# Will this change to a Trainium2 kernel pass its check?

The kernel runs 3 model parts in a row (gptneo, yuan, nllbd) on the 8 cores of one Trainium2 chip. It is written with Tile and Bass and kept as a source tree under src/, which a build step joins into one file. The check builds it, runs it in the instruction-level simulator with the race detector on, and compares the outputs with a reference. The source before the change passes.

## The change

~~~diff
--- a/src/common/exchange.py
+++ b/src/common/exchange.py
@@ -3,7 +3,8 @@
 def gather(k, out, src, sem):
     k.pool.remote_dma_broadcast_einops(out, src, k.sem[sem], k.sem["sent"], repeat="R p c -> S p R c")
 def gather_rows(k, out, src, sem):
-    k.pool.remote_dma_broadcast_einops(out, src, k.sem[sem], k.sem["sent"], repeat="R (j t) c -> S (R j) t c", sizes={"t": 8})
-def scatter(k, out, src, sem):
-    k.pool.remote_dma_broadcast_einops(out, src, k.sem[sem], k.sem["sent"], rearrange="R p S c -> S p R c")
+    pattern = "R (j t) c -> S (R j) t c"
+    k.pool.remote_dma_broadcast_einops(out, src, k.sem[sem], k.sem["sent"], repeat=pattern, sizes={"t": 8})
+def scatter(k, out, src, sem, sent="sent"):
+    k.pool.remote_dma_broadcast_einops(out, src, k.sem[sem], k.sem[sent], rearrange="R p S c -> S p R c")
 
--- a/src/gptneo/down.py
+++ b/src/gptneo/down.py
@@ -21,5 +21,5 @@
         evac.copy(k, engine, out, k.psum["down1"][n][:, :]).then_inc(done, 1)
     k.pool.wait_ge(sem["down_act"], 2)
     k.pool.wait_ge(sem["down_dve"], 2)
-    exchange.scatter(k, at["parts"][:, :, :], at["part"][:, :, :], "got_parts")
+    exchange.scatter(k, at["parts"][:, :, :], at["part"][:, :, :], "got_parts", "sent_part")
 
--- a/src/gptneo/plan.py
+++ b/src/gptneo/plan.py
@@ -3,6 +3,7 @@
     "n1_dve", "n1_pe", "n1_act",
     "up_pe", "up_act",
     "down_pe", "down_act", "down_dve",
+    "sent_part",
     "sum_pe", "sum_act", "sum_dve",
     "got_parts", "got_y0t", "got_y0",
 )
--- a/src/schedule.py
+++ b/src/schedule.py
@@ -16,9 +16,9 @@
     keys_values = yuan_load.keys(k) + yuan_load.values(k)
     w_qk = [(*pair, None) for c in range(2) for pair in yuan_load.projection(k, c)]
     stream.feed(k, 0, load.up(k) + load.down(k))
-    stream.feed(k, yuan.KEY_LOADS[0], keys_values[:12], ahead=4)
+    stream.feed(k, yuan.KEY_LOADS, keys_values[:16], ahead=4)
     stream.feed(k, yuan.W_LOADS, w_qk, ahead=4)
-    stream.feed(k, yuan.KEY_LOADS[12], keys_values[12:])
+    stream.feed(k, yuan.VALUE_LOADS, keys_values[16:])
     stream.feed(k, nllbd.ATT_LOADS, [load for i in range(3) for load in nllbd_load.projection(k, i)])
     consts.make(k)
     k.act.wait_ge(k.sem["boot"], consts.BOOT)
@@ -34,10 +34,10 @@
     stream.batch(k, "w_v", yuan_load.projection(k, 2), k.act)
     vectors.emit(k)
     nllbd_vectors.emit(k)
-    for n in range(yuan.EARLY[0]):
+    for n in range(yuan.EARLY):
         keys.emit(k, n)
     finish.emit(k)
-    for n in range(yuan.EARLY[0], yuan.EARLY[1]):
+    for n in range(yuan.EARLY, 32):
         keys.emit(k, n)
 def yuan_layer(k):
     project.emit(k)
@@ -46,11 +46,7 @@
     consts.causal(k, nllbd.NEG)
     stream.batch(k, "w_o", yuan_load.w_o(k), k.pool)
     exchange.gather(k, k.at["y0_all"][:, :, :], k.at["y0"][:, :], "got_y0")
-    first = yuan.EARLY[1]
-    for n in range(32):
-        if first + n < 32:
-            keys.emit(k, first + n)
-        scores.emit(k, n)
+    scores.emit(k)
     soft.emit(k)
     values.emit(k)
     output.emit(k)
@@ -85,7 +81,7 @@
     )
     pe.warm(k, 8)
     k.dve.nop().then_inc(sem["att_done"], 1)
-    k.pool.wait_ge(sem["sent"], 8 * exchange.SENT)
+    k.pool.wait_ge(sem["sent"], 7 * exchange.SENT)
     k.pool.nop().then_inc(sem["att_sent"], 1)
 def mlp_half(k):
     at, sem = k.at, k.sem
@@ -100,14 +96,14 @@
     k.sp.wait_ge(sem["got_y2"], exchange.ALL)
     k.sp.clobber_nop([k.sp.lower_ap(at["y2_all"][:, :, :])])
     k.sp.nop().then_inc(sem["y2_here"], 1)
-    k.pool.wait_ge(sem["sent"], 11 * exchange.SENT)
+    k.pool.wait_ge(sem["sent"], 10 * exchange.SENT)
     k.pool.nop().then_inc(sem["mlp_done"], 1)
 def run(k):
     with k.tc.tile_critical(name="gptneo_yuan", no_gpsimd_drain=True):
         gptneo_layer(k)
         yuan_layer(k)
         pe.warm(k, 10)
-        k.pool.wait_ge(k.sem["sent"], 5 * exchange.SENT)
+        k.pool.wait_ge(k.sem["sent"], 4 * exchange.SENT)
         for name in ("y0", "y1"):
             k.sp.wait_ge(k.sem["got_" + name], exchange.ALL)
             k.sp.clobber_nop([k.sp.lower_ap(k.at[name + "_all"][:, :, :])])
--- a/src/yuan/config.py
+++ b/src/yuan/config.py
@@ -2,9 +2,9 @@
 WIDTH, HEADS, DEPTH, PAST = 2048, 2, 128, 128
 COLS = WIDTH // 8
 EPS, SCALE = 1e-06, 0.088388348
-EARLY = 14, 24
-KEY_LOADS = (*range(END_LOADS, END_LOADS + 12), *range(END_LOADS + 16, END_LOADS + 20))
-W_LOADS = END_LOADS + 12
+EARLY = 14
+KEY_LOADS = END_LOADS
+W_LOADS = END_LOADS + 16
 VALUE_LOADS = END_LOADS + 20
 LAST_LOADS = END_LOADS + 36
 EIGHT = ("core_a", "core_b", "hbm")
--- a/src/yuan/keys.py
+++ b/src/yuan/keys.py
@@ -1,8 +1,8 @@
-from src.common import evac, pe
+from src.common import evac, exchange, pe
 from src.common.names import LOAD, RING
 from src.yuan import config
 def emit(k, n):
-    at, sem, i, bank = k.at, k.sem, config.KEY_LOADS[n // 2], k.bf16("keys", n % 4)
+    at, sem, i, bank = k.at, k.sem, config.KEY_LOADS + n // 2, k.bf16("keys", n % 4)
     k.pe.wait_ge(sem[f"ring{i % RING}"], LOAD * (i // RING + 1))
     if n >= 4:
         k.pe.wait_ge(sem["kt_dve" if n % 2 else "kt_act"], n // 2 - 1)
@@ -11,6 +11,8 @@
     out = at["kt"][:, n, :].rearrange("p (c r s) -> p c r s", c=8, r=8)
     tile = bank.rearrange("p (r c s) -> p c r s", c=8, r=8)
     engine, done = ((k.act, sem["kt_act"]), (k.dve, sem["kt_dve"]))[n % 2]
+    if n in (27, 28):
+        engine.wait_ge(sem["sent_part"], exchange.SENT)
     engine.wait_ge(sem["kt_pe"], n + 1)
     evac.copy(k, engine, out, tile).then_inc(done, 1)
 
--- a/src/yuan/scores.py
+++ b/src/yuan/scores.py
@@ -1,18 +1,18 @@
 from src.yuan import rotate
-def emit(k, n):
+def emit(k):
     at, sem = k.at, k.sem
-    if n == 0:
-        k.pe.wait_ge(sem["rot_dve"], rotate.SPREAD)
-        k.pe.wait_ge(sem["qkv_act"], 1)
-    k.pe.wait_ge(sem["kt_dve" if n % 2 else "kt_act"], n // 2 + 1)
+    k.pe.wait_ge(sem["rot_dve"], rotate.SPREAD)
+    k.pe.wait_ge(sem["qkv_act"], 1)
+    k.pe.wait_ge(sem["kt_act"], 16)
+    k.pe.wait_ge(sem["kt_dve"], 16)
     for h in range(2):
-        for f in range(4):
-            c = 2 * f + h
-            mm = k.pe.matmul(
-                k.psum["scores"][h][32 * f : 32 * f + 32, 0:128],
-                at["spread"][:, 4 * h + f, n * 32 : n * 32 + 32], at["kt"][:, n, c * 128 : c * 128 + 128],
-                start=n == 0, stop=n == 31, tile_position=(0, 32 * f),
-            )
-        if n == 31:
-            mm.then_inc(sem["sc_pe"], 1)
+        for n in range(32):
+            for f in range(4):
+                c = 2 * f + h
+                mm = k.pe.matmul(
+                    k.psum["scores"][h][32 * f : 32 * f + 32, 0:128],
+                    at["spread"][:, 4 * h + f, n * 32 : n * 32 + 32], at["kt"][:, n, c * 128 : c * 128 + 128],
+                    start=n == 0, stop=n == 31, tile_position=(0, 32 * f),
+                )
+        mm.then_inc(sem["sc_pe"], 1)
 
~~~

## Review

The diff moves the wait of the scatter in src/gptneo/down.py from "sent" to "sent_part" and lets keys 27 and 28 wait for it. Which tiles of src/ are named kt, part, parts or sent, where are they placed, and who waits on "sent"?

~~~text
$ grep -rnE '"kt"|"part"|"parts"|"sent"|"sent_part"|exchange\.(scatter|gather|SENT)|KEY_LOADS|VALUE_LOADS|W_LOADS|EARLY' src
src/gptneo/down.py:19:        out = at["part"][:, 2 * n : 2 * n + 2, :].rearrange("p a c -> p (a c)")
src/gptneo/down.py:24:    exchange.scatter(k, at["parts"][:, :, :], at["part"][:, :, :], "got_parts")
src/gptneo/finish.py:11:        mm = k.pe.matmul(acc, at["perm"][:, :], at["parts"][:, r, :], start=False, stop=r == 7)
src/gptneo/finish.py:34:    exchange.gather(k, at["msgs0"][:, :, :], at["msg0"][:, :], "got_y0t")
src/nllbd/mlp.py:40:    exchange.scatter(k, at["parts3"][:, :, :], at["part3"][:, :, :], "got_parts3")
src/nllbd/merge.py:27:    exchange.gather(k, at[f"all_x{u + 2}"][:, :, :], msg[:, :], f"got_x{u + 2}")
src/nllbd/finish.py:14:    exchange.gather(k, at["y2_all"][:, :, :], at["y2"][:, :], "got_y2")
src/nllbd/attend.py:44:    exchange.gather_rows(k, mixes, mixt, arrived)
src/schedule.py:19:    stream.feed(k, yuan.KEY_LOADS[0], keys_values[:12], ahead=4)
src/schedule.py:20:    stream.feed(k, yuan.W_LOADS, w_qk, ahead=4)
src/schedule.py:21:    stream.feed(k, yuan.KEY_LOADS[12], keys_values[12:])
src/schedule.py:37:    for n in range(yuan.EARLY[0]):
src/schedule.py:40:    for n in range(yuan.EARLY[0], yuan.EARLY[1]):
src/schedule.py:48:    exchange.gather(k, k.at["y0_all"][:, :, :], k.at["y0"][:, :], "got_y0")
src/schedule.py:49:    first = yuan.EARLY[1]
src/schedule.py:88:    k.pool.wait_ge(sem["sent"], 8 * exchange.SENT)
src/schedule.py:103:    k.pool.wait_ge(sem["sent"], 11 * exchange.SENT)
src/schedule.py:110:        k.pool.wait_ge(k.sem["sent"], 5 * exchange.SENT)
src/common/arena.py:14:        ("part", [128, 8, 256], BF16), ("parts", [128, 8, 256], BF16), ("b_up", [1, 1024], BF16),
src/common/arena.py:18:    (B, 65536, (("kt", [128, 32, 1024], BF16),)),
src/common/semaphores.py:7:    "sent",
src/common/exchange.py:4:    k.pool.remote_dma_broadcast_einops(out, src, k.sem[sem], k.sem["sent"], repeat="R p c -> S p R c")
src/common/exchange.py:6:    k.pool.remote_dma_broadcast_einops(out, src, k.sem[sem], k.sem["sent"], repeat="R (j t) c -> S (R j) t c", sizes={"t": 8})
src/common/exchange.py:8:    k.pool.remote_dma_broadcast_einops(out, src, k.sem[sem], k.sem["sent"], rearrange="R p S c -> S p R c")
src/yuan/config.py:5:EARLY = 14, 24
src/yuan/config.py:6:KEY_LOADS = (*range(END_LOADS, END_LOADS + 12), *range(END_LOADS + 16, END_LOADS + 20))
src/yuan/config.py:7:W_LOADS = END_LOADS + 12
src/yuan/config.py:8:VALUE_LOADS = END_LOADS + 20
src/yuan/output.py:6:    exchange.gather(k, at["mixes"][:, :, :], at["mixt"][:, :], "got_mix")
src/yuan/output.py:26:    exchange.gather(k, flat[0].rearrange("p (r c) -> p r c", r=8), flat[1], "got_y1")
src/yuan/values.py:9:        i = config.VALUE_LOADS + g // 2
src/yuan/project.py:20:            i = config.W_LOADS + 2 * c + t // 8
src/yuan/scores.py:13:                at["spread"][:, 4 * h + f, n * 32 : n * 32 + 32], at["kt"][:, n, c * 128 : c * 128 + 128],
src/yuan/keys.py:5:    at, sem, i, bank = k.at, k.sem, config.KEY_LOADS[n // 2], k.bf16("keys", n % 4)
src/yuan/keys.py:11:    out = at["kt"][:, n, :].rearrange("p (c r s) -> p c r s", c=8, r=8)
~~~

The grep placed "part", "parts" and "kt" in src/common/arena.py lines 14 and 18, listed the waits on "sent" in src/schedule.py lines 88, 103 and 110, and showed the scatters in down.py and nllbd/mlp.py. Hazards so far: kt over part or parts, and the counts of "sent". Which bytes does each region of the arena hold, and who else lies under kt?

~~~text
$ cat -n src/common/arena.py | sed -n '1,70p'
1	from math import prod
2	from src.common.names import BF16, F32
3	BASE, END = 16512, 229344
4	A = BASE
5	B = A + 65536
6	D = B + 65536
7	E = D + 24576
8	LANES = (
9	    (A, 65536, (("w_up", [128, 16, 1024], BF16), ("w_down", [128, 8, 2048], BF16))),
10	    (B, 2048, (("gb3", [6, 1024], BF16),)),
11	    (B + 32768, 1024, (("gb_rows", [32, 128], BF16), ("x_own", [128, 256], BF16))),
12	    (B + 40960, 24576, (
13	        ("x", [128, 2048], BF16), ("h", [128, 2048], BF16), ("ht", [128, 16, 128], BF16), ("hidt", [128, 8, 128], BF16),
14	        ("part", [128, 8, 256], BF16), ("parts", [128, 8, 256], BF16), ("b_up", [1, 1024], BF16),
15	    )),
16	    (B + 40960, 512, (("y0sq", [128, 256], BF16),)),
17	    (A, 65536, (("kv", [128, 32, 1024], BF16),)),
18	    (B, 65536, (("kt", [128, 32, 1024], BF16),)),
19	    (D, 24576, (("w_qkv", [128, 3, 8, 512], BF16),)),
20	    (E, 8192, tuple((f"turn{i}", [128, 256], F32) for i in (1, 2, 3, 4))),
21	    (E, 8192, (
22	        ("p0", [128, 128], F32), ("p1", [128, 128], F32), ("pn", [128, 256], BF16), ("pt", [128, 256], BF16),
23	        ("pd", [128, 8, 256], BF16),
24	    )),
25	    (E, 8192, (("y1_all", [128, 16, 70], F32),)),
26	    (E + 8192, 16384, (("spread", [128, 8, 1024], BF16),)),
27	    (D, 24576, (("pick", [8, 8, 128], BF16), ("causal", [128, 128], BF16))),
28	    (E + 8192, 16384, (
29	        ("mixes3", [128, 8, 128], BF16), ("mixesc", [128, 8, 128], BF16), ("parts3", [128, 8, 128], BF16),
30	        ("all_x2", [128, 8, 70], F32), ("all_x3", [128, 8, 70], F32), ("y2_all", [128, 8, 128], BF16),
31	    )),
32	    (B, 65536, (
33	        ("w_att", [128, 4, 8, 128], BF16), ("w_o3", [128, 8, 128], BF16), ("w_co3", [128, 8, 128], BF16),
34	        ("w_up3", [128, 8, 512], BF16), ("w_down3", [128, 4, 1024], BF16),
35	    )),
36	    (A, 65536, (
37	        ("mem", [128, 3, 1024], BF16), ("memt", [128, 8, 384], BF16), ("w_ck", [128, 8, 128], BF16),
38	        ("w_cv", [128, 8, 128], BF16), ("h3", [128, 1024], BF16), ("ht3", [128, 8, 128], BF16), ("mv3", [128, 2], F32),
39	        ("rstd3", [128, 1], F32), ("qkt", [128, 256], BF16), ("qct", [128, 128], BF16), ("v3", [128, 128], BF16),
40	        ("p3", [128, 2, 384], BF16), ("inv3", [128, 2, 128], BF16), ("pt3", [128, 2, 384], BF16),
41	        ("shift3", [128, 2], F32), ("tot3", [128, 2], F32), ("mixt3", [128, 128], BF16), ("mixtc", [128, 128], BF16),
42	        ("own_x2", [128, 128], F32), ("msg_x2", [128, 70], F32), ("msg_x3", [128, 70], F32),
43	        ("own_x3", [128, 128], F32), ("x_own3", [128, 64], F32), ("hidt3", [128, 512], BF16),
44	        ("part3", [128, 8, 128], BF16), ("y2", [128, 128], BF16),
45	    )),
46	    (E + 24576, END - E - 24576, (
47	        ("ident", [128, 128], BF16), ("perm", [128, 128], BF16), ("unperm", [128, 128], BF16), ("ones", [1, 128], BF16),
48	        ("mhalf", [128, 1], F32), ("spare", [128, 1], F32), ("own8", [128, 8], F32),
49	        ("gb", [128, 32], F32), ("b_down", [1, 256], BF16), ("g_next", [1, 256], BF16), ("g_next32", [128, 2], F32),
50	        ("stats", [128, 4, 6], F32), ("mv", [128, 2], F32), ("rstd", [128, 1], F32), ("y0", [128, 256], BF16),
51	        ("msg0", [128, 129], F32), ("msgs0", [128, 8, 129], F32), ("y0_all", [128, 8, 256], BF16),
52	        ("w_o", [128, 16, 256], BF16), ("turns", [1, 192], BF16), ("cos", [128, 128], F32), ("sin", [128, 64], F32),
53	        ("ms", [128, 1], F32), ("rs", [128, 1], F32), ("rsq", [128, 1], F32), ("q16", [128, 256], BF16),
54	        ("v16", [128, 256], BF16), ("s_new", [128, 2], F32), ("p_new", [128, 2], F32), ("shift", [128, 2], F32),
55	        ("sum", [128, 2], F32), ("tot", [128, 2], F32), ("diag0", [128, 128], BF16), ("diag1", [128, 128], BF16),
56	        ("mixt", [128, 256], BF16), ("mixes", [128, 8, 256], BF16), ("y1", [128, 2, 70], F32),
57	        ("gb3f", [128, 6, 8], F32), ("own3t", [128, 6], F32), ("up3t", [128, 4], F32), ("kct", [128, 384], BF16),
58	        ("vc", [128, 384], BF16), ("own3", [6, 128], BF16), ("cols3", [3, 128], BF16), ("up3", [4, 128], BF16),
59	    )),
60	)
61	def spots():
62	    out = {}
63	    for base, room, tensors in LANES:
64	        at = base
65	        for name, shape, dtype in tensors:
66	            out[name] = (at, shape, dtype)
67	            at += -(-prod(shape[1:]) * (4 if dtype == F32 else 2) // 32) * 32
68	        assert at <= base + room, (tensors[0][0], at - base, room)
69	    return out
70	def place(nc, name, offset, shape, dtype):
~~~

With B as base, part starts after x, h, ht and hidt, at 40960 + 3*4096 + 2048 = 55296, which is kt row 27 of 2048 bytes; part covers rows 27 and 28, parts 29 and 30, b_up 31, ht 24 and 25, hidt 26. Open: readers of those tiles, y0sq, the "sent" counts, the ring of loads and PSUM banks. In which order does src/schedule.py emit keys, finish, projections and loads?

~~~text
$ cat -n src/schedule.py | sed -n '1,64p'
1	from src.common import bias, consts, exchange, pe, stream
2	from src.common.names import ACT, BF16, DVE
3	from src.gptneo import down, finish, load, norm, up
4	from src.nllbd import attend, memory, merge, mlp, plan, project as nllbd_project
5	from src.nllbd import config as nllbd
6	from src.nllbd import finish as nllbd_finish
7	from src.nllbd import load as nllbd_load
8	from src.nllbd import norm as nllbd_norm
9	from src.nllbd import vectors as nllbd_vectors
10	from src.yuan import keys, output, project, rotate, scores, soft, values, vectors
11	from src.yuan import config as yuan
12	from src.yuan import load as yuan_load
13	def gptneo_layer(k):
14	    stream.batch(k, "rows", load.rows(k), k.act)
15	    stream.batch(k, "small", load.small(k), k.act)
16	    keys_values = yuan_load.keys(k) + yuan_load.values(k)
17	    w_qk = [(*pair, None) for c in range(2) for pair in yuan_load.projection(k, c)]
18	    stream.feed(k, 0, load.up(k) + load.down(k))
19	    stream.feed(k, yuan.KEY_LOADS[0], keys_values[:12], ahead=4)
20	    stream.feed(k, yuan.W_LOADS, w_qk, ahead=4)
21	    stream.feed(k, yuan.KEY_LOADS[12], keys_values[12:])
22	    stream.feed(k, nllbd.ATT_LOADS, [load for i in range(3) for load in nllbd_load.projection(k, i)])
23	    consts.make(k)
24	    k.act.wait_ge(k.sem["boot"], consts.BOOT)
25	    consts.table(k, ACT.Gelu_apprx_tanh)
26	    norm.emit(k)
27	    stream.batch(k, "cos", yuan_load.small(k), k.pool)
28	    stream.batch(k, "small3", nllbd_load.small(k), k.pool)
29	    load.own_columns(k)
30	    consts.later(k)
31	    up.emit(k)
32	    consts.table(k, ACT.Exp)
33	    down.emit(k)
34	    stream.batch(k, "w_v", yuan_load.projection(k, 2), k.act)
35	    vectors.emit(k)
36	    nllbd_vectors.emit(k)
37	    for n in range(yuan.EARLY[0]):
38	        keys.emit(k, n)
39	    finish.emit(k)
40	    for n in range(yuan.EARLY[0], yuan.EARLY[1]):
41	        keys.emit(k, n)
42	def yuan_layer(k):
43	    project.emit(k)
44	    rotate.emit(k)
45	    bias.make(k)
46	    consts.causal(k, nllbd.NEG)
47	    stream.batch(k, "w_o", yuan_load.w_o(k), k.pool)
48	    exchange.gather(k, k.at["y0_all"][:, :, :], k.at["y0"][:, :], "got_y0")
49	    first = yuan.EARLY[1]
50	    for n in range(32):
51	        if first + n < 32:
52	            keys.emit(k, first + n)
53	        scores.emit(k, n)
54	    soft.emit(k)
55	    values.emit(k)
56	    output.emit(k)
57	def attention(k):
58	    at, sem = k.at, k.sem
59	    stream.feed(k, nllbd.ATT_LOADS + 3, nllbd_load.attention(k))
60	    nllbd_load.own_columns(k)
61	    k.pe.wait_ge(sem["causal"], 2)
62	    nllbd_norm.emit(k, 0, at["y1_all"], "got_y1")
63	    nllbd_project.own(k)
64	    k.pe.wait_ge(sem["proj_act"], 2)
~~~

The arena put parts in kt rows 29 and 30, which the diff leaves without any wait of their own, and the grep showed a read of parts in src/gptneo/finish.py line 11. Which engines read and write in src/gptneo/finish.py, and in what order do they wait on got_parts and each other?

~~~text
$ cat -n src/gptneo/finish.py | sed -n '1,60p'
1	from src.common import exchange
2	from src.common.names import ACT, BF16, OP
3	def emit(k):
4	    at, sem = k.at, k.sem
5	    acc = k.psum["y0"][0][:, 0:256]
6	    k.pe.wait_ge(sem["x_own"], 16)
7	    k.pe.matmul(acc, at["perm"][:, :], at["x_own"][:, :], start=True, stop=False)
8	    k.pe.matmul(acc, at["ones"][:, :], at["b_down"][:, :], start=False, stop=False)
9	    k.pe.wait_ge(sem["got_parts"], exchange.ALL)
10	    for r in range(8):
11	        mm = k.pe.matmul(acc, at["perm"][:, :], at["parts"][:, r, :], start=False, stop=r == 7)
12	    mm.then_inc(sem["sum_pe"], 1)
13	    k.dve.wait_ge(sem["sum_pe"], 1)
14	    k.dve.tensor_copy(at["y0"][:, :], acc).then_inc(sem["sum_dve"], 1)
15	    k.act.wait_ge(sem["sum_dve"], 1)
16	    k.act.activation(
17	        at["y0sq"][:, :], at["y0"][:, :], ACT.Square, accum_out=at["msg0"][:, 128:129]
18	    ).then_inc(sem["sum_act"], 1)
19	    k.pe.wait_ge(sem["sum_dve"], 1)
20	    k.pe.wait_ge(sem["vec_dve"], 3)
21	    for i in range(2):
22	        k.pe.transpose(
23	            k.bf16("y0t")[:, i * 128 : i * 128 + 128], at["y0"][:, i::2], at["ident"][:, :]
24	        ).then_inc(sem["sum_pe"], 1)
25	    k.dve.wait_ge(sem["vec_dve"], 3)
26	    k.dve.wait_ge(sem["sum_pe"], 3)
27	    for i in range(2):
28	        k.dve.tensor_scalar(
29	            at["msg0"][:, i * 64 : i * 64 + 64].bitcast(BF16), k.bf16("y0t")[:, i * 128 : i * 128 + 128],
30	            at["g_next32"][:, i : i + 1], None, op0=OP.mult,
31	        ).then_inc(sem["sum_dve"], 1)
32	    k.pool.wait_ge(sem["sum_act"], 1)
33	    k.pool.wait_ge(sem["sum_dve"], 3)
34	    exchange.gather(k, at["msgs0"][:, :, :], at["msg0"][:, :], "got_y0t")
~~~

finish.py orders parts: DVE waits sum_pe 1 (line 13) and ACT waits sum_dve 1 (line 15) before keys 14 and up, so rows 29 and 30 follow their PE reads. Open: the ring, now fed sixteen key loads (two keys each, by n // 2), then W_LOADS, PSUM banks and part. Where are feed, ahead and the RING, LOAD and END_LOADS counts of the diff set and used?

~~~text
$ grep -rnE 'def feed|ahead|RING|END_LOADS|ATT_LOADS|LAST_LOADS|kt_pe|kt_act|kt_dve|SENT\b|ALL =|"keys"|"proj"|"scores"' src
src/gptneo/down.py:2:from src.common.names import LOAD, RING
src/gptneo/down.py:8:        k.pe.wait_ge(sem[f"ring{i % RING}"], LOAD * (i // RING + 1))
src/gptneo/config.py:8:END_LOADS = 17
src/gptneo/up.py:1:from src.common.names import ACT, LOAD, RING
src/gptneo/up.py:8:        k.pe.wait_ge(sem[f"ring{i % RING}"], LOAD * (i // RING + 1))
src/gptneo/load.py:3:SMALL = 3
src/nllbd/config.py:1:from src.yuan.config import LAST_LOADS
src/nllbd/config.py:5:ATT_LOADS = LAST_LOADS
src/nllbd/config.py:6:MEM_LOADS = LAST_LOADS + 4
src/nllbd/config.py:7:O_LOADS = LAST_LOADS + 7, LAST_LOADS + 8
src/nllbd/config.py:8:UP_LOADS = LAST_LOADS + 9
src/nllbd/config.py:9:DOWN_LOADS = LAST_LOADS + 11
src/nllbd/mlp.py:2:from src.common.names import LOAD, RING
src/nllbd/mlp.py:7:        k.pe.wait_ge(sem[f"ring{i % RING}"], LOAD * (i // RING + 1))
src/nllbd/mlp.py:26:        k.pe.wait_ge(sem[f"ring{i % RING}"], LOAD * (i // RING + 1))
src/nllbd/project.py:2:from src.common.names import LOAD, RING
src/nllbd/project.py:6:    for i in range(config.ATT_LOADS, config.ATT_LOADS + 3):
src/nllbd/project.py:7:        k.pe.wait_ge(sem[f"ring{i % RING}"], LOAD * (i // RING + 1))
src/nllbd/project.py:12:            mm = k.pe.matmul(k.psum["proj"][c][:, 0:128], lhst, rhs, start=n == 0, stop=n == 7)
src/nllbd/project.py:15:    q, kt, v = (bank[:, 0:128] for bank in k.psum["proj"])
src/nllbd/project.py:23:    at, sem, i = k.at, k.sem, config.ATT_LOADS + 3
src/nllbd/project.py:24:    k.pe.wait_ge(sem[f"ring{i % RING}"], LOAD * (i // RING + 1))
src/nllbd/project.py:27:        mm = k.pe.matmul(k.psum["proj"][0][:, 0:128], at["w_att"][:, 3, t, :], at["ht3"][:, t, :], start=n == 0, stop=n == 7)
src/nllbd/project.py:30:    q = k.psum["proj"][0][:, 0:128]
src/nllbd/merge.py:2:from src.common.names import ACT, BF16, LOAD, OP, RING
src/nllbd/merge.py:12:    k.pe.wait_ge(sem[f"ring{i % RING}"], LOAD * (i // RING + 1))
src/nllbd/memory.py:2:from src.common.names import LOAD, RING
src/nllbd/memory.py:7:        k.pe.wait_ge(sem[f"ring{i % RING}"], LOAD * (i // RING + 1))
src/nllbd/load.py:11:SMALL = 16
src/schedule.py:19:    stream.feed(k, yuan.KEY_LOADS[0], keys_values[:12], ahead=4)
src/schedule.py:20:    stream.feed(k, yuan.W_LOADS, w_qk, ahead=4)
src/schedule.py:22:    stream.feed(k, nllbd.ATT_LOADS, [load for i in range(3) for load in nllbd_load.projection(k, i)])
src/schedule.py:59:    stream.feed(k, nllbd.ATT_LOADS + 3, nllbd_load.attention(k))
src/schedule.py:88:    k.pool.wait_ge(sem["sent"], 8 * exchange.SENT)
src/schedule.py:103:    k.pool.wait_ge(sem["sent"], 11 * exchange.SENT)
src/schedule.py:110:        k.pool.wait_ge(k.sem["sent"], 5 * exchange.SENT)
src/common/banks.py:10:    "keys": (4, 5, 6, 7),
src/common/banks.py:13:    "scores": (0, 1),
src/common/banks.py:17:    "proj": (0, 1, 2),
src/common/semaphores.py:1:from src.common.names import RING
(71 lines in all)
~~~

The grep showed ring waits by index modulo RING, END_LOADS at 17 and banks 4 to 7 for keys, but its list stopped before stream.py, exchange.py and keys.py. Does feed in src/common/stream.py hold a load back until an earlier one is done?

~~~text
$ cat -n src/common/stream.py | sed -n '1,60p'
1	from src.common.names import LOAD, RING
2	def feed(k, first, loads, ahead=6):
3	    for i, (dst, src, gate) in enumerate(loads, first):
4	        if gate:
5	            k.sp.wait_ge(k.sem[gate[0]], gate[1])
6	        if i >= ahead:
7	            k.sp.wait_ge(k.sem[f"ring{(i - ahead) % RING}"], LOAD * ((i - ahead) // RING + 1))
8	        k.sp.dma_start(dst, src).then_inc(k.sem[f"ring{i % RING}"], LOAD)
9	def batch(k, sem, loads, engine):
10	    for dst, src in loads:
11	        engine.dma_start(dst, src).then_inc(k.sem[sem], 16)
~~~

The banks of keys were shown as 4 to 7 in src/common/banks.py, and the diff moves keys 24 to 31 ahead of project.emit. What names share banks 4 to 7 there?

~~~text
$ grep -rnE '^.*(\(|: |= ).*' src/common/banks.py
1:PLAN = {
2:    "gain1": (4,),
3:    "turn1": (0, 1, 2, 3),
4:    "hid1": (4, 5),
5:    "down1": (0, 1, 2, 3),
6:    "turns": (2,),
7:    "columns": (3,),
8:    "y0": (0,),
9:    "y0t": (1,),
10:    "keys": (4, 5, 6, 7),
11:    "qkv": (3, 0, 1),
12:    "qt": (2,),
13:    "scores": (0, 1),
14:    "mix": (2,),
15:    "y1": (3,),
16:    "turn3": (6, 7),
17:    "proj": (0, 1, 2),
18:    "scores_own": (3, 0),
19:    "weights": (6, 7),
20:    "mix3": (1,),
21:    "mem": (6, 7),
22:    "merge": (4,),
23:    "mem_keys": (2,),
24:    "mem_values": (0,),
25:    "scores_mem": (3, 2),
26:    "hid3": (0, 1),
27:    "down3": (2, 3),
28:    "y2": (6,),
29:    "awake": (5,),
~~~

Keys 27 and 28 wait for sent_part to reach exchange.SENT, a value that no printed line has shown, and the diff takes the scatter away from "sent". What are SENT and ALL in src/common/exchange.py?

~~~text
$ cat -n src/common/exchange.py | sed -n '1,10p'
1	ALL = 16
2	SENT = 16
3	def gather(k, out, src, sem):
4	    k.pool.remote_dma_broadcast_einops(out, src, k.sem[sem], k.sem["sent"], repeat="R p c -> S p R c")
5	def gather_rows(k, out, src, sem):
6	    k.pool.remote_dma_broadcast_einops(out, src, k.sem[sem], k.sem["sent"], repeat="R (j t) c -> S (R j) t c", sizes={"t": 8})
7	def scatter(k, out, src, sem):
8	    k.pool.remote_dma_broadcast_einops(out, src, k.sem[sem], k.sem["sent"], rearrange="R p S c -> S p R c")
~~~

stream.py lines 6 and 7 hold load i behind i-ahead, exchange.py gives SENT 16, and banks.py gives 4 to 7 to keys and 3, 0, 1 to qkv. Open: scores.py now finishes half h 0 wholly before half 1, so its first sc_pe increment comes with kt still to be read. Who waits on sc_pe or gates a load by it, kt_pe or down_pe, and who reads ht, hidt and b_up?

~~~text
$ grep -rnE 'sc_pe|kt_pe|"down_pe"|"ht"|"hidt"|"b_up"|"up_pe"|"gb3"|"y0sq"|RING =|"kv"|got_parts"|rot_pe' src
src/gptneo/down.py:12:                k.psum["down1"][n][:, :], at["hidt"][:, j, :], at["w_down"][:, j, n * 512 : n * 512 + 512],
src/gptneo/down.py:16:                mm.then_inc(sem["down_pe"], 1)
src/gptneo/down.py:20:        engine.wait_ge(sem["down_pe"], n + 1)
src/gptneo/down.py:24:    exchange.scatter(k, at["parts"][:, :, :], at["part"][:, :, :], "got_parts")
src/gptneo/norm.py:29:            evac.affine(k, engine, at["ht"][:, t, :], tile, gain, bias).then_inc(done, 1)
src/gptneo/plan.py:4:    "up_pe", "up_act",
src/gptneo/plan.py:5:    "down_pe", "down_act", "down_dve",
src/gptneo/plan.py:7:    "got_parts", "got_y0t", "got_y0",
src/gptneo/up.py:16:                at["w_up"][:, t, j * 128 : j * 128 + 128], at["ht"][:, t, :],
src/gptneo/up.py:23:            at["b_up"][:, j * 128 : j * 128 + 128], at["ones"][:, :],
src/gptneo/up.py:27:            mm.then_inc(sem["up_pe"], 1)
src/gptneo/up.py:29:        k.act.wait_ge(sem["up_pe"], half + 1)
src/gptneo/up.py:31:            at["hidt"][:, 4 * half : 4 * half + 4, :], k.psum["hid1"][half][:, :].rearrange("p (j n) -> p j n", j=4),
src/gptneo/finish.py:9:    k.pe.wait_ge(sem["got_parts"], exchange.ALL)
src/gptneo/finish.py:17:        at["y0sq"][:, :], at["y0"][:, :], ACT.Square, accum_out=at["msg0"][:, 128:129]
src/gptneo/load.py:19:        (k.at["b_up"][:, :], k.ins["gptneo_b_up"][:].unsqueeze(0)),
src/nllbd/config.py:16:    **{f"nllbd_{n}": (EIGHT,) for n in (*OWN, *COLUMNS, "b_up")},
src/nllbd/vectors.py:11:        vectors.columns(k, bank[:, 6 * t : 6 * t + 6], at["gb3"], 8, t)
src/nllbd/load.py:7:        out += [(k.at["gb3"][2 * u + i : 2 * u + i + 1, :], vec(f"{c}_{n}").unsqueeze(0)) for i, c in enumerate("gb")]
src/nllbd/load.py:10:    return out + [(k.at["up3"][:, :], vec("b_up").rearrange("(j n) -> j n", n=128))]
src/nllbd/load.py:18:    return [(k.at["w_att"][:, i, :, :], tiles(k, ("w_q", "w_k", "w_v", "w_cq")[i]), ("sc_pe", 2))]
src/common/arena.py:10:    (B, 2048, (("gb3", [6, 1024], BF16),)),
src/common/arena.py:13:        ("x", [128, 2048], BF16), ("h", [128, 2048], BF16), ("ht", [128, 16, 128], BF16), ("hidt", [128, 8, 128], BF16),
src/common/arena.py:14:        ("part", [128, 8, 256], BF16), ("parts", [128, 8, 256], BF16), ("b_up", [1, 1024], BF16),
src/common/arena.py:16:    (B + 40960, 512, (("y0sq", [128, 256], BF16),)),
src/common/arena.py:17:    (A, 65536, (("kv", [128, 32, 1024], BF16),)),
src/yuan/soft.py:11:        k.dve.wait_ge(sem["sc_pe"], h + 1)
src/yuan/values.py:14:                mix[:, g, :, :], at["kv"][:, g, r * 128 : r * 128 + 128], weights,
src/yuan/plan.py:3:    "kt_pe", "kt_act", "kt_dve",
src/yuan/plan.py:6:    "sc_pe", "soft_dve", "soft_act",
src/yuan/scores.py:17:            mm.then_inc(sem["sc_pe"], 1)
src/yuan/load.py:7:    past, gates = blocks(k.ins["yuan_k_past"]), {0: ("up_pe", 2), 16: ("down_pe", 4)}
src/yuan/load.py:8:    return [(k.at["kv"][:, n : n + 2, :], past[:, n : n + 2, :], gates.get(n)) for n in range(0, 32, 2)]
src/yuan/load.py:11:    return [(k.at["kv"][:, n : n + 2, :], past[:, n : n + 2, :], ("kt_pe", n + 2)) for n in range(0, 32, 2)]
src/yuan/keys.py:9:    tiles = [at["kv"][:, n, r * 128 : r * 128 + 128] for r in range(8)]
src/yuan/keys.py:10:    pe.transposes(k, bank, tiles).then_inc(sem["kt_pe"], 1)
src/yuan/keys.py:14:    engine.wait_ge(sem["kt_pe"], n + 1)
~~~

sc_pe 2 gates w_att in src/nllbd/load.py line 18 and soft.py line 11 waits h+1, so the half-by-half order leaves w_att safe; the lines show ht, hidt and b_up read in up.py and down.py. The name awake owns bank 5, inside the banks of keys: who warms there, and who waits on kt_act or kt_dve?

~~~text
$ grep -rnE 'warm|awake|kt_act|kt_dve|"turn3"|"mem"\]|"merge"|k\.sem = |alloc_sem|semaphore|RING|"sent_|LOAD =' src
src/gptneo/down.py:2:from src.common.names import LOAD, RING
src/gptneo/down.py:8:        k.pe.wait_ge(sem[f"ring{i % RING}"], LOAD * (i // RING + 1))
src/gptneo/up.py:1:from src.common.names import ACT, LOAD, RING
src/gptneo/up.py:8:        k.pe.wait_ge(sem[f"ring{i % RING}"], LOAD * (i // RING + 1))
src/nllbd/norm.py:13:    pe.warm(k, (7, 0, 7)[u])
src/nllbd/norm.py:17:        pe.transposes(k, k.bf16("turn3", part), tiles).then_inc(sem["ln_pe"], 1)
src/nllbd/norm.py:22:        tile = k.bf16("turn3", t // 4)[:, t % 4 * 128 : t % 4 * 128 + 128]
src/nllbd/mlp.py:2:from src.common.names import LOAD, RING
src/nllbd/mlp.py:7:        k.pe.wait_ge(sem[f"ring{i % RING}"], LOAD * (i // RING + 1))
src/nllbd/mlp.py:26:        k.pe.wait_ge(sem[f"ring{i % RING}"], LOAD * (i // RING + 1))
src/nllbd/project.py:2:from src.common.names import LOAD, RING
src/nllbd/project.py:7:        k.pe.wait_ge(sem[f"ring{i % RING}"], LOAD * (i // RING + 1))
src/nllbd/project.py:24:    k.pe.wait_ge(sem[f"ring{i % RING}"], LOAD * (i // RING + 1))
src/nllbd/merge.py:2:from src.common.names import ACT, BF16, LOAD, OP, RING
src/nllbd/merge.py:6:    at, sem, acc, i = k.at, k.sem, k.psum["merge"][0][:, 0:128], config.O_LOADS[u]
src/nllbd/merge.py:12:    k.pe.wait_ge(sem[f"ring{i % RING}"], LOAD * (i // RING + 1))
src/nllbd/merge.py:19:        k.dve.tensor_copy(kept[:, :], acc).then_inc(sem["merge"], 1)
src/nllbd/merge.py:21:        k.dve.tensor_tensor(kept[:, :], acc, at["own_x2"][:, :], OP.add).then_inc(sem["merge"], 1)
src/nllbd/merge.py:22:    k.dve.wait_ge(sem["merge"], done + 1)
src/nllbd/merge.py:23:    k.dve.bn_stats(msg[:, 64:70], kept[:, :]).then_inc(sem["merge"], 1)
src/nllbd/merge.py:24:    k.act.wait_ge(sem["merge"], done + 1)
src/nllbd/merge.py:25:    k.act.activation(msg[:, 0:64].bitcast(BF16), kept[:, :], ACT.Copy).then_inc(sem["merge"], 1)
src/nllbd/merge.py:26:    k.pool.wait_ge(sem["merge"], done + 3)
src/nllbd/plan.py:8:    "merge_pe", "merge",
src/nllbd/memory.py:2:from src.common.names import LOAD, RING
src/nllbd/memory.py:7:        k.pe.wait_ge(sem[f"ring{i % RING}"], LOAD * (i // RING + 1))
src/nllbd/memory.py:11:        pe.transposes(k, k.bf16("mem", a % 2), [at["mem"][:, a, t::8] for t in range(8)]).then_inc(sem["mem_pe"], 1)
src/nllbd/finish.py:7:    pe.warm(k, 7)
src/nllbd/attend.py:12:    pe.warm(k, 3 + u)
src/nllbd/load.py:15:    out = [(k.at["mem"][:, :, :], k.ins["nllbd_mem"][:, :].rearrange("(p a) c -> p a c", a=3), None)]
src/schedule.py:71:    pe.warm(k, 2)
src/schedule.py:74:    pe.warm(k, 2)
src/schedule.py:86:    pe.warm(k, 8)
src/schedule.py:94:    pe.warm(k, 8)
src/schedule.py:109:        pe.warm(k, 10)
src/common/kit.py:2:from src.common import arena, banks, names, semaphores
src/common/kit.py:9:        self.sem = {n: tc.alloc_semaphore(n, fresh=True) for n in semaphores.ALL}
src/common/banks.py:16:    "turn3": (6, 7),
src/common/banks.py:22:    "merge": (4,),
src/common/banks.py:29:    "awake": (5,),
(61 lines in all)
~~~

These lines show pe.warm in schedule.py lines 71 to 109 and nllbd, after the yuan scores; the kt_act lines fell outside the list, so that part is unanswered. The diff hands the scatter in src/gptneo/down.py its own local semaphore. In lib/concourse, what does remote_dma_broadcast_einops demand of its local semaphore, and by how much is it raised?

~~~text
$ grep -rnE 'def remote_dma_broadcast|local_sem|max_semaphores|NUM_SEMAPHORES|num_semaphores|out of semaphores' lib/concourse
(library or docs, not printed)
~~~

kit.py line 9 allocates one semaphore for each name in semaphores.ALL, and the diff adds sent_part to src/gptneo/plan.py. How does src/common/semaphores.py gather the names?

~~~text
$ cat -n src/common/semaphores.py | sed -n '1,30p'
1	from src.common.names import RING
2	from src.gptneo import plan as gptneo
3	from src.nllbd import plan as nllbd
4	from src.yuan import plan as yuan
5	SHARED = (
6	    *(f"ring{i}" for i in range(RING)),
7	    "sent",
8	    "boot", "spare", "mask", "spread",
9	    "vec_pe", "vec_dve",
10	)
11	ALL = SHARED + gptneo.SEMAPHORES + yuan.SEMAPHORES + nllbd.SEMAPHORES
~~~

The grep in lib/concourse did not give the raise of a local semaphore; it pointed to open_sends.py line 654, about GpSimd not having waited for a send's count, which was not read further. semaphores.py line 11 picks sent_part up from the plan. Left open: that rule and the unread kt_act waiters. Does the changed kernel pass the check?

## Verdict

1. The change emits keys 24 to 31 before project.emit, runs scores half by half, and counts the down scatter on sent_part.
2. arena.py lines 12 to 18 put part in kt rows 27 and 28, since 40960 + 3*4096 + 2048 = 55296 = 27*2048. The old code emitted these keys beside the scores; now DVE (27) and ACT (28) wait sent_part 16, SENT in exchange.py line 2. Only scatter in down.py is given that semaphore, so a gather such as finish.py line 34 cannot meet the wait.
3. parts fills rows 29 and 30: PE reads it (finish.py line 11), DVE waits sum_pe 1 and ACT sum_dve 1 before these keys. The reads of ht, hidt and b_up in up.py and down.py are matmul operands, likely PE ahead of the transposes that raise kt_pe.
4. Banks 4 to 7 of keys are apart from qkv 3, 0, 1.
5. Loads keep consecutive indices: 17 + 16 = 33, + 4 = 37, and stream.py chains them. Gates up_pe 2 and down_pe 4 come from work ahead of keys, so no cycle was seen.
6. w_att waits sc_pe 2, so half 0 finishing first does not release kt.
7. The waits on sent drop by one each: 4, 7, 10.
8. Open and weightiest: Pool has no wait on sent_part in the diff, and open_sends.py line 654 names a rule on GpSimd waits. Whether it applies was not read; likely it does not.

Forecast: passes.

## The check

~~~text
tile_stack_gptneo_yuan_nllbd.py: 45 modules, 1175 lines
Relative error of output 0 in the simulator: 2.730e-03
Relative error of output 1 in the simulator: 3.980e-03
Relative error of output 2 in the simulator: 6.624e-03
1 passed
~~~

## What the pass rests on

The verdict's run showed that the changed kernel passes, with relative errors from 2.730e-03 to 6.624e-03, so the open Pool rule did not stop it. The safety seems to rest most on sent_part before the overwrite of part by kt rows 27 and 28. Does the check object when key 27 on DVE loses that wait and key 28 on ACT keeps it?

The wait on sent_part in src/yuan/keys.py holds DVE for key 27 and ACT for key 28 until the down scatter has read part, whose bytes start at B + 55296 and fill kt rows 27 and 28. Without it for key 27, DVE follows finish.py, which shows that the parts of other cores arrived here but not that this core's own part was fully sent. Its write into row 27 should then be unordered with the scatter's read, which the race detector should name as RaceCondition.

~~~diff
--- a/src/yuan/keys.py
+++ b/src/yuan/keys.py
@@ -11,7 +11,7 @@
     out = at["kt"][:, n, :].rearrange("p (c r s) -> p c r s", c=8, r=8)
     tile = bank.rearrange("p (r c s) -> p c r s", c=8, r=8)
     engine, done = ((k.act, sem["kt_act"]), (k.dve, sem["kt_dve"]))[n % 2]
-    if n in (27, 28):
+    if n == 28:
         engine.wait_ge(sem["sent_part"], exchange.SENT)
     engine.wait_ge(sem["kt_pe"], n + 1)
     evac.copy(k, engine, out, tile).then_inc(done, 1)
~~~

The kernel should build, and the simulator should stop with a RaceCondition between the DVE copy of key 27 into kt and the read of part by the scatter issued on Pool in src/gptneo/down.py line 24.

~~~text
tile_stack_gptneo_yuan_nllbd.py: 45 modules, 1175 lines
E   concourse.bass_interp.WorkerRaceCondition: Worker process crashed during simulation: 3 (exit code 1), 5 (exit code 1), 6 (exit code 1), 7 (exit code 1), 8 (exit code 1)
E   Worker 3 raised bass_rust.RaceCondition: Single-core race (core 2)
E   WRITE(timed_kernel/kt_108) without proper synchronization with prior op READ(timed_kernel/part_103) that updates sent_part to 16, but this WRITE only waited on sent_part >= 0. The prior op reads the source of core 2's remote-DMA group 0: 4 of 8 directions arrived; core 2 semaphore 131: arrival value 2, this WRITE is ordered after 16; core 7 semaphore 131: arrival value 4, this WRITE is ordered after 0; core 5 semaphore 131: arrival value 6, this WRITE is ordered after 0; core 4 semaphore 131: arrival value 6, this WRITE is ordered after 0 (semaphore values counted in increments since the start of the program).
E   Prior Instruction I-671 :  PL RemoteDMABroadcastHostgenTriggerAnt out=[dt.bfloat16@timed_kernel/parts_104_set:[[2048, 128], [1, 2048]]] in=[dt.bfloat16@timed_kernel/part_103_set:[[2048, 128], [1, 2048]]] contiguous_bytes=512 remote_sem=131 remote_sem_name=got_parts local_sem_update=SyncUpdate(sync_type='semaphore', id=127, ant_name='sent_part', update_mode='sem-add-imm', update_value=16, update_reg=None) src_stride_d=512 src_stride_i=262144 src_stride_j=0 dst_stride_s=512 dst_stride_i=262144 dst_stride_j=0 dim_i=128 dim_j=1 dst_shared=False cce=0 cce_dtype=0 replica_group_size=8 port_peer_only=False  layer=timed_kernel
E   Current Instruction I-1062 : DVE TensorCopy wait:S[kt_pe]>=28 out=[dt.bfloat16@timed_kernel/kt_108_set+27648:[[32768, 128], [1, 1024]]] in=[dt.bfloat16@bank7_set:[[1024, 128], [16, 8], [128, 8], [1, 16]]]  update:S[kt_dve]++1 layer=timed_kernel
E   Prior READ AP: PhysicalAccessPattern(ap=[[2048, 128], [1, 256]], offset=0, dtype=dt.bfloat16, dynamic_ap_info=None, memref='timed_kernel/part_103', memsetref='timed_kernel/part_103_set', shape_register=None, bass_ap=None)
E   Current WRITE AP: PhysicalAccessPattern(ap=[[32768, 128], [1, 1024]], offset=27648, dtype=dt.bfloat16, dynamic_ap_info=None, memref='timed_kernel/kt_108', memsetref='timed_kernel/kt_108_set', shape_register=None, bass_ap=None)
E   Shadow view of prior READ:362
E   Shadow view of current WRITE:607
E   Prior Instruction Traceback:
E     File "test_sim_stack_gptneo_yuan_nllbd.py", line 1161, in test_tile_stack_gptneo_yuan_nllbd
E       _rtest()
E     File "test_sim_stack_gptneo_yuan_nllbd.py", line 867, in test_tile_stack_gptneo_yuan_nllbd
E       _ret = tile_stack_gptneo_yuan_nllbd_kernel(tc, ins, outs)
E     File "src/main.py:13, in tile_stack_gptneo_yuan_nllbd_kernel
E       schedule__run(k)
E     File "src/schedule.py:103, in schedule__run
E       schedule__gptneo_layer(k)
E     File "src/schedule.py:33, in schedule__gptneo_layer
E       gptneo_down__emit(k)
E     File "src/gptneo/down.py:24, in gptneo_down__emit
E       common_exchange__scatter(k, at["parts"][:, :, :], at["part"][:, :, :], "got_parts", "sent_part")
E     File "src/common/exchange.py:9, in common_exchange__scatter
E       k.pool.remote_dma_broadcast_einops(out, src, k.sem[sem], k.sem[sent], rearrange="R p S c -> S p R c")
E     File "concourse/bass.py", line 830, in remote_dma_broadcast_einops
E   Current Instruction Traceback:
E     File "test_sim_stack_gptneo_yuan_nllbd.py", line 1161, in test_tile_stack_gptneo_yuan_nllbd
E       _rtest()
E     File "test_sim_stack_gptneo_yuan_nllbd.py", line 867, in test_tile_stack_gptneo_yuan_nllbd
E       _ret = tile_stack_gptneo_yuan_nllbd_kernel(tc, ins, outs)
E     File "src/main.py:13, in tile_stack_gptneo_yuan_nllbd_kernel
E       schedule__run(k)
E     File "src/schedule.py:103, in schedule__run
E       schedule__gptneo_layer(k)
E     File "src/schedule.py:41, in schedule__gptneo_layer
E       yuan_keys__emit(k, n)
E     File "src/yuan/keys.py:17, in yuan_keys__emit
E       common_evac__copy(k, engine, out, tile).then_inc(done, 1)
E     File "src/common/evac.py:3, in common_evac__copy
E       return engine.activation(out, tile, common_names__ACT.Copy) if engine is k.act else engine.tensor_copy(out, tile)
E   caused by RuntimeError: in instruction I-1062: OpDebugInfo(OpDebugInfoData { op_name: None, tensorizer_id: None, filename: Some("tile_stack_gptneo_yuan_nllbd.py"), lineno: Some(279), bass_funcname: Some("common_evac__copy"), kernel_name: Some("test_tile_stack_gptneo_yuan_nllbd:timed_kernel"), 
E   (The other workers' errors are in this exception's `raised`, and on stderr.)
1 failed
~~~

## Why

In src/common/arena.py, part fills kt rows 27 and 28. The change emits those keys before project.emit, and in src/yuan/keys.py DVE (key 27) and ACT (key 28) wait for sent_part to reach 16, raised by the scatter in src/gptneo/down.py. That version passed. With the wait taken from key 27 alone, worker 3 raised RaceCondition: the DVE write to kt at offset 27648 met the scatter's read of part; of the four arrivals listed, it was ordered after core 2's, not those at cores 4, 5 and 7. The runs do not isolate the ACT wait for key 28, nor the choice of sent_part over sent. In these runs, the write over a send's source failed where it was ordered after only some of the send's reads, and held where some order put it after all of them.

Read before the verdict: src/common/arena.py:1-70, src/schedule.py:1-64, src/gptneo/finish.py:1-60, src/common/stream.py:1-60, src/common/exchange.py:1-10, src/common/semaphores.py:1-30.
